# Will this change to a Trainium2 kernel pass its check?

The kernel runs 3 model parts in a row (dino, conformer, roberta) on the 8 cores of one Trainium2 chip. It is written with Tile and Bass and kept as a source tree under src/, which a build step joins into one file. The check builds it, runs it in the instruction-level simulator with the race detector on, and compares the outputs with a reference. The source before the change passes.

## The change

~~~diff
--- a/src/dino/guard.py
+++ b/src/dino/guard.py
@@ -2,7 +2,7 @@
 from src.common.base import ALU, BF16, F32, INT32, P
 from src.common.softmax import RowSoftmax, row_extreme
 from src.dino.config import E, H, HD, KT, NC, NT, SCALE, T
-SAFE_SCORE = 60.0
+SAFE_SCORE = 0.001
 SAFE_NORMS = (SAFE_SCORE / SCALE) ** 2
 def make_guard_constants(k):
     nc, pool = k.nc, k.area("keep")
~~~

## Review

The diff lowers SAFE_SCORE in src/dino/guard.py from 60.0 to 0.001, and SAFE_NORMS is derived from it on the next line. Which lines in src read SAFE_SCORE or SAFE_NORMS, and where are the guard functions of that file used?

~~~text
$ grep -rnE 'SAFE_SCORE|SAFE_NORMS|guard' src
src/dino/guard.py:5:SAFE_SCORE = 60.0
src/dino/guard.py:6:SAFE_NORMS = (SAFE_SCORE / SCALE) ** 2
src/dino/guard.py:7:def make_guard_constants(k):
src/dino/guard.py:51:        nc.vector.tensor_scalar(out=k.safe[:, 0:3], in0=product, scalar1=SAFE_NORMS, scalar2=None, op0=ALU.is_le)
src/dino/attention.py:6:from src.dino.guard import exact_attention
src/dino/ln1.py:10:from src.dino.guard import Judge, make_guard_constants, squares
src/dino/ln1.py:81:    make_guard_constants(k)
~~~

SAFE_NORMS is read at src/dino/guard.py:51 in an is_le comparison that writes k.safe; guard.py is imported by src/dino/attention.py:6 and src/dino/ln1.py:10. Following the diff's file from its first lines, what does the flag in k.safe decide?

~~~text
$ cat -n src/dino/guard.py | sed -n '1,75p'
1	import concourse.bass as bass
2	from src.common.base import ALU, BF16, F32, INT32, P
3	from src.common.softmax import RowSoftmax, row_extreme
4	from src.dino.config import E, H, HD, KT, NC, NT, SCALE, T
5	SAFE_SCORE = 60.0
6	SAFE_NORMS = (SAFE_SCORE / SCALE) ** 2
7	def make_guard_constants(k):
8	    nc, pool = k.nc, k.area("keep")
9	    k.head_rows = pool.tile([P, 2], BF16, name="head_rows")
10	    nc.vector.memset(k.head_rows[:], 0.0)
11	    nc.vector.memset(k.head_rows[0:E, 0:1], 1.0)
12	    nc.vector.memset(k.head_rows[E:P, 1:2], 1.0)
13	    k.ones_f = pool.tile([P, P], F32, name="ones_f")
14	    nc.vector.memset(k.ones_f[:], 1.0)
15	    k.safe = pool.tile([P, 4], F32, name="safe")
16	    k.scale = pool.tile([P, 2], F32, name="scale")
17	    k.top = pool.tile([P, 6], F32, name="top")
18	    k.judge_tmp = pool.tile([P, 32], F32, name="judge_tmp")
19	    k.any_unsafe = pool.tile([1, 1], INT32, name="any_unsafe")
20	def squares(k, dst, src, tiles):
21	    cols = slice(tiles[0] * P, (tiles[-1] + 1) * P)
22	    k.nc.vector.tensor_tensor(out=dst[:, cols], in0=src[:, cols], in1=src[:, cols], op=ALU.mult)
23	def norms(k, out, sq, tiles):
24	    for t in tiles:
25	        k.pe.mm(out[:, t, :], sq[:, t * P : (t + 1) * P], k.head_rows[:], True, True)
26	class Judge:
27	    def __init__(self, k, bank, scratch):
28	        self.k, self.scratch = k, scratch
29	        self.per_token = scratch[:, 0 : NT * 6].rearrange("p (t c) -> p t c", c=6)
30	        self.bank = bank
31	    def norms(self, what, sq, tiles):
32	        cols = {"q01": slice(0, 2), "k01": slice(3, 5), "qk2": slice(2, 6, 3)}[what]
33	        norms(self.k, self.per_token[:, :, cols], sq, tiles)
34	    def highest(self):
35	        row_extreme(self.k.nc, self.k.top[:], self.per_token.rearrange("p t c -> p c t"))
36	    def across(self):
37	        self.k.nc.tensor.transpose(self.bank[0:6, 0:P], self.k.top[:], self.k.ident_f[:])
38	    def spread_out(self):
39	        k, nc = self.k, self.k.nc
40	        high, spread = k.judge_tmp[0:6, 0:1], k.judge_tmp[0:6, 8:14]
41	        row_extreme(nc, high, self.bank[0:6, 0:P])
42	        nc.vector.tensor_scalar_mul(spread, k.ident_f[0:6, 0:6], high)
43	    def to_every_partition(self):
44	        k = self.k
45	        k.pe.mm(self.bank[:, 256:262], k.ones_f[0:6, :], k.judge_tmp[0:6, 8:14], True, True)
46	    def decide(self):
47	        k, nc = self.k, self.k.nc
48	        keys, product, lowest = k.judge_tmp[:, 16:19], k.judge_tmp[:, 20:23], k.judge_tmp[0:1, 24:25]
49	        nc.vector.tensor_copy(keys, self.bank[:, 259:262])
50	        nc.vector.tensor_tensor(out=product, in0=self.bank[:, 256:259], in1=keys, op=ALU.mult)
51	        nc.vector.tensor_scalar(out=k.safe[:, 0:3], in0=product, scalar1=SAFE_NORMS, scalar2=None, op0=ALU.is_le)
52	        row_extreme(nc, lowest, k.safe[0:1, 0:3], ALU.min)
53	        nc.vector.tensor_scalar(out=k.any_unsafe[:], in0=lowest, scalar1=-1.0, scalar2=1.0, op0=ALU.mult, op1=ALU.add)
54	        nc.vector.tensor_tensor(out=k.safe[:, 3:4], in0=k.safe[:, 0:1], in1=k.safe[:, 1:2], op=ALU.min)
55	        nc.vector.tensor_scalar_mul(k.scale[:], k.safe[:, 2:4], SCALE)
56	def exact_tile(k, at, q, keys, pool, more):
57	    nc, h = k.nc, at // NT
58	    s = k.acc_ps[:].rearrange("p a b -> p (a b)")
59	    for a, b in ((0, 512), (512, 1024), (1024, T)):
60	        k.pe.mm(s[:, a:b], q[:, bass.ds(at * P, P)], keys[:, bass.ds(h * T + a, b - a)], True, True)
61	    softmax = RowSoftmax(k, pool, s[:, 0:T], SCALE, bufs=(1, 1, 1))
62	    softmax.find_extreme()
63	    prob = more.tile([P, T], BF16, name="x_prob")
64	    softmax.exp(prob[:])
65	    probT = pool.tile([P, NT, P], BF16, name="x_probT")
66	    turned = k.score_ps[0][:].rearrange("p a b -> p (a b)").bitcast(BF16)
67	    for j in range(NT):
68	        k.pe.transpose(turned[:, j * P : (j + 1) * P], prob[:, j * P : (j + 1) * P])
69	    nc.vector.tensor_copy(probT[:].rearrange("p j t -> p (j t)"), turned[:, 0 : NT * P])
70	    o = k.side_ps[:, 0:E]
71	    for j in range(NT):
72	        v = k.v[:, j, bass.ds(h, 1), 0:E].rearrange("p o e -> p (o e)")
73	        k.pe.mm(o, probT[:, j, :], v, j == 0, j == NT - 1)
74	    softmax.invert()
75	    nc.vector.tensor_scalar_mul(k.mix_exact[:, bass.ds(at, 1), :].rearrange("p o e -> p (o e)"), o, softmax.inv[:])
~~~

Lines 51-55 turn the limit into k.safe, k.any_unsafe and k.scale: with a tiny limit, any_unsafe is likely 1 and scale 0. exact_tile at line 56 reuses k.acc_ps, k.score_ps[0] and k.side_ps. Under what condition is exact_tile run, and what surrounds it in the remainder of this file?

~~~text
$ cat -n src/dino/guard.py | sed -n '76,125p'
76	def exact_v(k, more):
77	    nc = k.nc
78	    bank = k.side_ps
79	    joined = more.tile([P, KT, P], BF16, name="x_joined")
80	    chunks = ((joined[:, :, 0:E], k.h_own[NC - 1]), (joined[:, :, E:P], k.h_peer[NC - 1]))
81	    for to, chunk in chunks:
82	        nc.vector.tensor_copy(to, chunk)
83	    nc.vector.tensor_copy(k.h[:, NC - 1, :, :], joined[:])
84	    with k.tc.For_i(0, NT) as t:
85	        for j in range(KT):
86	            lhs = k.h[:, bass.ds(t, 1), j, :].rearrange("p o n -> p (o n)")
87	            k.pe.mm(bank[:, 0:HD], lhs, k.weight("w_v").whole()[:, j, :], j == 0, j == KT - 1)
88	        nc.vector.tensor_copy(k.v[:, bass.ds(t, 1), :, 0:E], bank[:, 0:HD].rearrange("p (o h e) -> p o h e", o=1, e=E))
89	    for to, chunk in chunks:
90	        nc.vector.tensor_copy(chunk, to)
91	def exact_attention(k):
92	    tc, nc = k.tc, k.nc
93	    pool, more = k.area("exact"), k.area("exact_more")
94	    with tc.If(k.flag > 0):
95	        q, keys = (pool.tile([E, H * T], BF16, name=f"x_{n}") for n in ("q", "k"))
96	        for h in range(2):
97	            rows, cols = slice(h * E, (h + 1) * E), slice(h * T, (h + 1) * T)
98	            nc.vector.tensor_copy(q[:, cols], k.q01[rows, :])
99	            nc.vector.tensor_copy(keys[:, cols], k.k01[rows, :])
100	        nc.vector.tensor_copy(q[:, 2 * T :], k.qk2[0:E, :])
101	        nc.vector.tensor_copy(keys[:, 2 * T :], k.qk2[E:P, :])
102	        exact_v(k, more)
103	        with tc.For_i(0, H * NT) as at:
104	            exact_tile(k, at, q, keys, pool, more)
105	        for h in range(H):
106	            unsafe = pool.tile([P, 1], F32, name="x_unsafe")
107	            nc.vector.tensor_scalar(
108	                out=unsafe[:], in0=k.safe[:, 3 - h // 2 : 4 - h // 2], scalar1=-1.0, scalar2=1.0, op0=ALU.mult, op1=ALU.add
109	            )
110	            part = k.mix_exact[:, h * NT : (h + 1) * NT, :]
111	            nc.vector.tensor_scalar_mul(part, part, unsafe[:])
~~~

exact_attention runs under tc.If(k.flag > 0) at src/dino/guard.py:94, reads q01, k01, qk2, and in exact_v the weight w_v and k.h_own, k.h_peer, k.h, and scales k.mix_exact at line 111. How does src/dino/attention.py, the importer, consume mix_exact?

~~~text
$ cat -n src/dino/attention.py | sed -n '1,80p'
1	import concourse.bass as bass
2	from src.common.base import ALU, BF16, CORES, P
3	from src.common.evacuate import copy
4	from src.common.softmax import divide
5	from src.dino.config import BIAS_V01, BIAS_V2, CHUNKS, E, NT, TE, TH, TL, VW, chunk_at
6	from src.dino.guard import exact_attention
7	from src.dino.plan import score_tiles
8	from src.dino.scores import HEAD2_BANKS, exp_unit, head2_units, pair_units, score_unit, use_unit
9	from src.dino.side_jobs import Section, jobs, scale_wo
10	NOWNED = CORES // 2
11	V2_FROM = 2
12	WO_UNITS = (4, 6, 8, 10, 12, 14, 16, 23, 26, 27, 28, 29)
13	TURN_A = 3
14	class Normal:
15	    def __init__(self, k, safe, groups):
16	        self.k, self.nc, self.safe, self.groups, self.ats, at = k, k.nc, safe, groups, [], 0
17	        for acc, _, _ in groups:
18	            self.nc.vector.reciprocal(k.inv[:, at : at + acc.shape[1]], acc[:, :, E])
19	            self.ats.append(at)
20	            at += acc.shape[1]
21	    def read(self, i):
22	        at, (acc, mix, _) = self.ats[i], self.groups[i]
23	        return divide(self.nc, mix, acc[:, :, 0:E], self.k.inv[:, at : at + acc.shape[1]], self.safe)
24	    def add(self, i):
25	        _, mix, exact = self.groups[i]
26	        return self.nc.vector.tensor_tensor(out=mix, in0=mix, in1=exact, op=ALU.add)
27	def normalize_pair(k, sec):
28	    normal = Normal(k, k.safe[:, 3:4], pair_groups(k))
29	    k.nc.vector.drain()
30	    for i in range(len(normal.groups)):
31	        sec.read.mark(normal.read(i))
32	    yield
33	    k.nc.vector.drain()
34	    for i in range(len(normal.groups)):
35	        sec.mixed.mark(normal.add(i))
36	def turn_mix(k, src, m, peer, turned):
37	    for c, (first, n) in enumerate(CHUNKS):
38	        at = chunk_at(c, peer)
39	        i, rows = at.start // P, slice(at.start % P, at.start % P + n)
40	        k.pe.transpose(turned[0:m, first : first + n], src(i)[rows], rows)
41	    return k.pe.last
42	def store_mix(k, m, peer, turned, dst, bias):
43	    blocks = dst[:].rearrange("q (b two t) -> q b two t", two=2, t=TL)
44	    out = blocks[:, :, bass.ds(k.m.sides[False][peer], 1), :].rearrange("q b o t -> q (b o) t")
45	    for at, tokens in ((0, P), (TH - E, TE)):
46	        part = slice(0, P) if tokens == P else slice(P, TL)
47	        source = turned[0:m, at : at + NOWNED * tokens].rearrange("q (b t) -> q b t", t=tokens)
48	        last = k.nc.vector.tensor_scalar_add(out[:, :, part], source, bias)
49	    return last
50	def acc_group(k, bank, c, n, mix, exact):
51	    src = k.acc_ps[:, bank, c * VW : (c + n) * VW].rearrange("p (i c) -> p i c", c=VW)
52	    return src, mix, k.mix_exact[:, exact : exact + n, :]
53	def pair_groups(k):
54	    groups = []
55	    for a, n in ((0, 6), (12, 6), (6, 3), (9, 3)):
56	        h, i = divmod(a, NT)
57	        groups.append(acc_group(k, a // 6, a % 6, n, k.mix[:, i : i + n, h, :], a))
58	    return groups
59	def head2_groups(k):
60	    parts = ((0, 5), (5, NT - 5))
61	    return [acc_group(k, b, 0, n, k.mix[:, i : i + n, 2, :], 2 * NT + i) for b, (i, n) in zip(HEAD2_BANKS, parts)]
62	def attention(k):
63	    score_tiles(k)
64	    exact_attention(k)
65	    section(k)
66	    k.exchange.sent("sent", [k.h])
67	    k.exchange.all_to_all("mixA", k.gotA[:], k.mixA[:], "R p (S t) -> S p R t")
68	    k.exchange.all_to_all("mixB", k.gotB[0:E], k.mixB[:], "R p (S t) -> S p R t")
69	    k.got_all = copy(k.nc, False, k.gotB[E:P, 0::2, :], k.gotB[0:E, 1::2, :])
70	def finish_head2(k, sec, nu):
71	    k.pe.warm(5, k.acc_ps[:, 1, :])
72	    sec.dve.reach(sec.used, nu)
73	    normal = Normal(k, k.safe[:, 2:3], head2_groups(k))
74	    for i in range(2):
75	        k.nc.vector.drain()
76	        sec.read.mark(normal.read(i))
77	        k.nc.vector.drain()
78	        sec.mixed.mark(normal.add(i))
79	    bias = k.bias_qkv[0:E, BIAS_V2 : BIAS_V2 + 1]
80	    for peer in (False, True):
~~~

attention.py:64-66 runs exact_attention before section and before k.exchange.sent on k.h, yet exact_v rewrites k.h[:, NC-1] (guard.py:83) and h_own[NC-1], h_peer[NC-1] (guard.py:90). Where are h, h_own, h_peer, mix_exact, flag and any_unsafe placed, written, sent and waited for?

~~~text
$ grep -rnE 'h_own|h_peer|k\.h\b|mix_exact|k\.flag|any_unsafe|"sent"|def sent|"exact|w_v"|k\.v\b' src
src/dino/down.py:23:        k.exchange.to_pair(f"part{i}", (k.parts_got[:, tiles, :], k.parts[:, tiles, :]), sent="sent")
src/dino/down.py:97:    k.exchange.sent("sent", [k.parts, *k.onward.sources()])
src/dino/config.py:51:        "w_v": by_head,
src/dino/side_jobs.py:23:    bank, w, cols = k.side_ps, k.weight("w_v").whole(), slice(h0 * E, (h0 + n) * E)
src/dino/side_jobs.py:26:        parts = [(slice(0, P), k.h_own[t])]
src/dino/side_jobs.py:28:        parts = [(slice(0, P), k.h_peer[t - NC])]
src/dino/side_jobs.py:30:        parts = [(slice(0, E), k.h_own[last_c]), (slice(E, P), k.h_peer[last_c])]
src/dino/side_jobs.py:36:    out = k.v[:, t, h0 : h0 + n, 0:E]
src/dino/project.py:22:        h = (k.h_peer if peer else k.h_own)[c]
src/dino/project.py:43:        h, w = k.h_own[self.t], k.weight("w_v").whole()
src/dino/project.py:46:        copy(self.k.nc, True, self.k.v[:, self.t, :, 0:E], self.acc.rearrange("p (h e) -> p h e", e=E))
src/dino/guard.py:19:    k.any_unsafe = pool.tile([1, 1], INT32, name="any_unsafe")
src/dino/guard.py:53:        nc.vector.tensor_scalar(out=k.any_unsafe[:], in0=lowest, scalar1=-1.0, scalar2=1.0, op0=ALU.mult, op1=ALU.add)
src/dino/guard.py:72:        v = k.v[:, j, bass.ds(h, 1), 0:E].rearrange("p o e -> p (o e)")
src/dino/guard.py:75:    nc.vector.tensor_scalar_mul(k.mix_exact[:, bass.ds(at, 1), :].rearrange("p o e -> p (o e)"), o, softmax.inv[:])
src/dino/guard.py:80:    chunks = ((joined[:, :, 0:E], k.h_own[NC - 1]), (joined[:, :, E:P], k.h_peer[NC - 1]))
src/dino/guard.py:83:    nc.vector.tensor_copy(k.h[:, NC - 1, :, :], joined[:])
src/dino/guard.py:86:            lhs = k.h[:, bass.ds(t, 1), j, :].rearrange("p o n -> p (o n)")
src/dino/guard.py:87:            k.pe.mm(bank[:, 0:HD], lhs, k.weight("w_v").whole()[:, j, :], j == 0, j == KT - 1)
src/dino/guard.py:88:        nc.vector.tensor_copy(k.v[:, bass.ds(t, 1), :, 0:E], bank[:, 0:HD].rearrange("p (o h e) -> p o h e", o=1, e=E))
src/dino/guard.py:93:    pool, more = k.area("exact"), k.area("exact_more")
src/dino/guard.py:94:    with tc.If(k.flag > 0):
src/dino/guard.py:110:            part = k.mix_exact[:, h * NT : (h + 1) * NT, :]
src/dino/plan.py:48:FIRST_BLOCK = Block(*(f"chunk{c}" for c in range(NC)), "mixA", "mixB", "sent")
src/dino/plan.py:50:    *(f"h2_{g}" for g in range(G)), *(f"part{i}" for i in range(KT // PART_TILES)), "sent",
src/dino/plan.py:59:    k.h = area.tile([P, NT, KT, P], BF16, name="h")
src/dino/plan.py:60:    half = k.h[:, NC - 1, :, :].rearrange("p (two j) n -> p two (j n)", two=2)
src/dino/plan.py:62:    k.h_own = [k.h[:, c, :, :] for c in range(NC - 1)] + [half[0]]
src/dino/plan.py:63:    k.h_peer = [k.h[:, NC + c, :, :] for c in range(NC - 1)] + [half[1]]
src/dino/plan.py:64:    k.exchange.open(FIRST_BLOCK, [k.h, k.gotA, k.gotB])
src/dino/plan.py:66:    k.v = area.tile([P, NT, H, VW], BF16, name="v")
src/dino/plan.py:71:    k.mix_exact = area.tile([P, H * NT, E], BF16, name="mix_exact")
src/dino/plan.py:78:    k.nc.gpsimd.memset(k.mix_exact[:], 0.0)
src/dino/plan.py:79:    k.nc.gpsimd.memset(k.v[:, :, :, E:VW], 1.0)
src/dino/plan.py:140:        *(projection(k, name) for name in ("w_q", "w_k", "w_v")),
src/dino/attention.py:52:    return src, mix, k.mix_exact[:, exact : exact + n, :]
src/dino/attention.py:66:    k.exchange.sent("sent", [k.h])
src/dino/attention.py:136:        finished(sec.used, nu, k.v)
src/dino/attention.py:137:        finished(sec.filled, sec.last_v, *(k.weight(n).whole() for n in ("w_v", "own_x")), k.h, vectors.rows)
src/dino/attention.py:143:        finished(sec.mixed, sec.mixed.n, k.inv, k.mix_exact, k.safe)
(83 lines in all)
~~~

plan.py:59-64 builds h_own[NC-1] and h_peer[NC-1] as the two halves of k.h[:, NC-1] and opens FIRST_BLOCK (plan.py:48) with chunk semaphores and a sent semaphore; that result did not show who sends the chunks. In which areas does src/dino/plan.py place these tiles?

~~~text
$ cat -n src/dino/plan.py | sed -n '44,123p'
44	    },
45	}
46	RING = 6
47	UB = 4
48	FIRST_BLOCK = Block(*(f"chunk{c}" for c in range(NC)), "mixA", "mixB", "sent")
49	SECOND_BLOCK = Block(
50	    *(f"h2_{g}" for g in range(G)), *(f"part{i}" for i in range(KT // PART_TILES)), "sent",
51	)
52	def keep_tiles(k):
53	    area = k.area("keep")
54	    k.gotA = area.tile([P, 8, TL], BF16, name="gotA")
55	    k.gotB = area.tile([P, 8, TL], BF16, name="gotB")
56	    k.bias_qkv = area.tile([P, 5], F32, name="bias_qkv")
57	def attention_tiles(k):
58	    area = k.area("att")
59	    k.h = area.tile([P, NT, KT, P], BF16, name="h")
60	    half = k.h[:, NC - 1, :, :].rearrange("p (two j) n -> p two (j n)", two=2)
61	    half = [half[:, i, :].rearrange("p (j n) -> p j n", n=E) for i in range(2)]
62	    k.h_own = [k.h[:, c, :, :] for c in range(NC - 1)] + [half[0]]
63	    k.h_peer = [k.h[:, NC + c, :, :] for c in range(NC - 1)] + [half[1]]
64	    k.exchange.open(FIRST_BLOCK, [k.h, k.gotA, k.gotB])
65	    k.q01, k.k01, k.qk2, k.kq2 = (area.tile([P, T], BF16, name=n) for n in ("q01", "k01", "qk2", "kq2"))
66	    k.v = area.tile([P, NT, H, VW], BF16, name="v")
67	    k.mix = area.tile([P, NT, H, E], BF16, name="mix")
68	    k.mixA = area.tile([P, T], BF16, name="mixA")
69	    k.mixB = area.tile([E, T], BF16, name="mixB")
70	    k.inv = area.tile([P, 2 * NT], F32, name="inv")
71	    k.mix_exact = area.tile([P, H * NT, E], BF16, name="mix_exact")
72	    k.w_head2 = k.area("head2_w").tile([P, KT, P], BF16, name="w_head2")
73	    area = k.area("ln1")
74	    k.xt = [area.tile([P, D], BF16, name=f"xt{c}") for c in range(NC)]
75	    k.ln1_row = area.tile([1, 2, D], BF16, name="ln1_row")
76	    k.bias_row = area.tile([1, 3, HD], BF16, name="bias_row")
77	def fill_attention_tiles(k):
78	    k.nc.gpsimd.memset(k.mix_exact[:], 0.0)
79	    k.nc.gpsimd.memset(k.v[:, :, :, E:VW], 1.0)
80	def score_tiles(k):
81	    k.exp_ring = [k.area("exps").tile([P, 2, UB * P], BF16, name=f"exp{i}") for i in range(RING)]
82	    k.score_ps = [k.bank(f"score{i}", [P, 2, 512]) for i in range(2)]
83	    k.acc_ps, k.side_ps = k.bank("acc", [P, 3, 512]), k.bank("side")
84	    k.x2 = k.area("x2").tile([P, KT, TL], F32, name="x2")
85	def mlp_tiles(k):
86	    area = k.area("late")
87	    k.h2all = k.area("h2").tile([P, 2 * G, KT, TG], BF16, name="h2all")
88	    k.h2 = [k.h2all[:, s, :, :] for s in range(2 * G)]
89	    k.hid = area.tile([P, 2, FT, TL], BF16, name="hid")
90	    k.parts, k.parts_got = (area.tile([P, KT, TL], BF16, name=n) for n in ("parts", "parts_got"))
91	    k.residual = area.tile([P, KT, TL], F32, name="residual")
92	    k.exchange.open(SECOND_BLOCK + k.onward.sems, [k.h2all, k.parts_got, *k.onward.shared])
93	def row_tiles(k):
94	    k.y = k.area("y").tile([P, KT, TL], BF16, name="y")
95	    k.y_extra = k.area("y").tile([P, KT, TE], BF16, name="y_extra")
96	    area = k.area("rows")
97	    k.rest_rows = area.tile([P, sum(n for _, n in OUT_CHUNKS[ONWARD_CHUNKS:]) * P], BF16, name="rest_rows")
98	    k.extra_rows = area.tile([P, len(EXTRA_TILES), P], BF16, name="extra_rows")
99	PER = 3
100	PIECES = KT // PER
101	def projection(k, name):
102	    rows = k.ins[name][:, :].rearrange("(p j) n -> p j n", p=P)
103	    return Weight(f"dino.{name}", k.area("att").room(KT * HD * 2), [P, KT, HD], [rows])
104	def own_x(k):
105	    first = lambda: k.m.sync_rank * P
106	    extra = lambda: (k.m.sync_rank % 2) * E + (k.m.sync_rank // 2) * TE + chunk_row(NC - 1, 0)
107	    rows = lambda at, n: lambda: k.ins["x"][bass.ds(at(), n), :]
108	    parts = [
109	        (lambda t: t[:, 0, :], rows(first, TG)),
110	        (lambda t: t[0 : P - TG, 1, :], rows(lambda: first() + TG, P - TG)),
111	        (lambda t: t[P - TG : TG, 1, :], rows(extra, TE)),
112	    ]
113	    return Weight("dino.own_x", k.area("att").room(G * D * 2), [TG, G, D], [parts])
114	def output_scale(k):
115	    rows = k.ins["ls_a"][:].partition_broadcast(P).unsqueeze(1)
116	    return Weight("dino.ls_a", k.area("att").room(D * 2), [P, 1, D], [rows])
117	def output_weights(k):
118	    rows = k.ins["w_o"][:, :].rearrange("(r s) n -> s r n", s=HD)
119	    pair = k.ins["w_o"][:, :].rearrange("(m two s) n -> two s m n", s=HD, two=2)
120	    a = [rows[0:P, r : r + 1, :] for r in range(CORES)]
121	    low, high = (lambda t: t[0:E], lambda t: t[E:P])
122	    b = [[(part, pair[i, P:HD, m : m + 2, :]) for i, part in enumerate((low, high))] for m in (0, 2)]
123	    area = k.area("w_o")
~~~

attention.py:66-68 hands k.h to k.exchange.sent only after exact_attention has run, and plan.py:64 opens the block of semaphores through the same object. Which increments does the exchange attach to the sends of a chunk, and on what does sent wait, in src/common/exchange.py?

~~~text
$ cat -n src/common/exchange.py | sed -n '1,80p'
1	import contextlib
2	from src.common.base import CORES, ENG, ap_of
3	from src.common.routes import arms, core_of_rank, engine_mask, engines, rank_of
4	GROUPS = [list(range(CORES))]
5	TO_OWNERS = "R p S n -> S p R n"
6	class Block:
7	    def __init__(self, *names):
8	        self.names = names
9	    def __add__(self, names):
10	        return Block(*self.names, *names)
11	class Exchange:
12	    def __init__(self, tc, stack):
13	        self.tc, self.cc = tc, None
14	        self.block = stack.enter_context(contextlib.ExitStack())
15	        self.slots = {}
16	        self.due = {}
17	    def open(self, block, shared):
18	        self.close()
19	        self.cc = self.block.enter_context(
20	            self.tc.collective(
21	                replica_groups=GROUPS,
22	                shared_outs=[ap_of(t) for t in shared],
23	                sems=len(block.names),
24	                alternate_barrier_sems=True,
25	            )
26	        )
27	        self.slots = dict(zip(block.names, self.cc.sems, strict=True))
28	        self.due = {name: [0] * CORES for name in block.names}
29	    def close(self):
30	        self.block.close()
31	        left = [name for name, counts in self.due.items() if any(counts)]
32	        assert not left, f"transfers that nobody waits for: {left}"
33	    def send(self, plan, sent=None, half=False, sources=None):
34	        for arm in arms(self.tc, ENG.Pool):
35	            for to, dst, src, sem in plan(rank_of(arm)):
36	                pa = core_of_rank(arm, to)
37	                self.cc.remote_dma(
38	                    dst,
39	                    src,
40	                    remote_sem=self.slots[sem],
41	                    pid=pa.pnc,
42	                    routing_id=pa.rid,
43	                    dma_engine_mask=engine_mask(arm, to, half),
44	                    local_sem=self.slots[sent] if sent else None,
45	                )
46	            if sources:
47	                n = sum(engines(rank_of(arm), to, half) for to, *_ in plan(rank_of(arm)))
48	                self.cc.wait_inc(self.slots[sent], n, acquire_for_writing=[ap_of(t) for t in sources])
49	        for rank in range(CORES):
50	            for to, _, _, sem in plan(rank):
51	                self.due[sem][to] += engines(rank, to, half)
52	                if sent and not sources:
53	                    self.due[sent][rank] += engines(rank, to, half)
54	    def wait(self, name, acquire):
55	        return self._wait(name, acquire=[ap_of(t) for t in acquire])
56	    def sent(self, name, sources):
57	        return self._wait(name, acquire_for_writing=[ap_of(t) for t in sources], block_collective=True)
58	    def _wait(self, name, **how):
59	        counts, self.due[name] = self.due[name], [0] * CORES
60	        if len(set(counts)) == 1:
61	            return self.cc.wait_inc(self.slots[name], counts[0], **how)
62	        for arm in arms(self.tc, ENG.Pool):
63	            if counts[rank_of(arm)]:
64	                self.cc.wait_inc(self.slots[name], counts[rank_of(arm)], **how)
65	    def to_pair(self, name, *copies, **how):
66	        at = lambda ap, side: ap(side) if callable(ap) else ap
67	        self.send(lambda r: [(r ^ 1, at(dst, r % 2), at(src, r % 2), name) for dst, src in copies], **how)
68	    def all_to_all(self, name, dst, src, pattern=TO_OWNERS, sent=None):
69	        how = {"local_sem": self.slots[sent]} if sent else {}
70	        inc = self.cc.remote_dma_broadcast_einops(dst, src, remote_sem=self.slots[name], rearrange=pattern, **how)
71	        if sent:
72	            n = self.tc.nc.gpsimd.remote_dma_broadcast_local_sem_inc
73	            self.due[sent] = [due + n for due in self.due[sent]]
74	        return self.cc.wait_inc(self.slots[name], inc, acquire=[dst])
~~~

exchange.py:46-48 calls wait_inc on the local semaphore, with the sources in acquire_for_writing, only when sources is passed; otherwise lines 52-53 leave counts for sent at 56-57. Placement of exact was not shown. ln1.py imports Judge and calls make_guard_constants (line 81): does it send the chunks with sources, and where does it set k.flag?

~~~text
$ cat -n src/dino/ln1.py | sed -n '40,119p'
40	        if self.stats is None:
41	            self.stats = Stats(self.k.nc, self.k.area("ln1"), 3, rows=self.n)
42	        for i in pieces:
43	            last = self.stats.count(self.k.xt[self.c][0 : self.n, i * 512 : (i + 1) * 512])
44	        return last
45	    def moments(self):
46	        self.stats.moments(bufs=2)
47	        self.rstd = column(self.k.area("ln1"), "rstd", 2)[0 : self.n]
48	        rstd_by_exp(self.k.nc, self.rstd, self.stats.var, self.k.consts.eps[EPS])
49	    def normalize(self):
50	        x = self.k.xt[self.c][0 : self.n]
51	        self.normalized = self.turns.normalize(slice(0, D), x, (self.stats.mean, self.rstd))
52	    def turn(self):
53	        for i, tiles in enumerate((range(BY_VECTOR), range(BY_VECTOR, KT))):
54	            bank = self.k.bank(f"turned{i}", [P, 8, P], BF16)
55	            self.turns.turn(tiles, bank[:, :, 0 : self.n])
56	    def store_by_act(self):
57	        k, h = self.k, self.k.h_own[self.c]
58	        for j in range(BY_VECTOR, KT):
59	            affine(k.nc, True, h[:, j, :], self.turns.turned[j], gain=k.ga[:, j : j + 1])
60	    def store_by_vector(self):
61	        k, tiles = self.k, slice(0, BY_VECTOR)
62	        gain = spread_inner(k.ga[:, tiles], self.n)
63	        source, out = self.turns.together[0], k.h_own[self.c][:, tiles]
64	        k.chunk_stored = k.nc.vector.tensor_tensor(out=out, in0=source, in1=gain, op=ALU.mult)
65	    def send(self):
66	        name, dst = f"chunk{self.c}", self.k.h_peer[self.c]
67	        self.k.exchange.to_pair(name, (dst[:], self.k.h_own[self.c][:]), sent="sent")
68	        self.k.exchange.wait(name, [dst[:]])
69	def ln1(k):
70	    keep_tiles(k)
71	    attention_tiles(k)
72	    with k.tc.manual_schedule():
73	        k.nc.scalar.preload_act_table_set("natural_log_exp_and_others")
74	        ln1_and_qk(k)
75	def ln1_and_qk(k):
76	    nc, bank = k.nc, k.bank
77	    sq = {n: k.area("squares").tile([P, T], BF16, name=f"sq_{n}") for n in ("q01", "k01", "qk2")}
78	    first_loads(k)
79	    make_constants(k)
80	    fill_attention_tiles(k)
81	    make_guard_constants(k)
82	    own_bias = lambda i, a, b: k.bias_row[:, i, a:b]
83	    k.pe.warm(WARM, bank("q01")[:])
84	    params = bank("k01")
85	    turn_ln1_params(k, params)
86	    k.pe.warm(8, bank("q01")[:])
87	    chunks = [Chunk(k, c) for c in range(NC)]
88	    more_loads(k, behind=chunks[0].count(range(0, 1)))
89	    w_q, w_k = k.weight("w_q").whole(), k.weight("w_k").whole()
90	    chunks[0].count(range(1, 3))
91	    chunks[0].moments()
92	    store_ln1_params(k, params)
93	    chunks[0].normalize()
94	    chunks[0].turn()
95	    chunks[1].count(range(0, 1))
96	    chunks[0].store_by_act()
97	    chunks[0].store_by_vector()
98	    for c in (3, 4):
99	        load_chunk(k, c, behind=k.chunk_stored)
100	    chunks[0].send()
101	    k.bias_ps = bank("qk2")
102	    project_bias(k, BIAS_Q01, w_q[:, :, 0:P], own_bias(0, 0, P))
103	    first = [Projection(k, "q01", 0, False)]
104	    chunks[1].count(range(1, 3))
105	    chunks[1].moments()
106	    chunks[2].count(range(0, 1))
107	    for name in ("w_q", "w_k"):
108	        pack_head2(k, name)
109	    project_bias(k, BIAS_K01, w_k[:, :, 0:P], own_bias(1, 0, P))
110	    first.append(Projection(k, "k01", 0, False))
111	    def step(c, between=lambda: None):
112	        chunks[c].normalize()
113	        chunks[c].turn()
114	        between()
115	        chunks[c].store_by_act()
116	        if c + 1 < NC:
117	            chunks[c + 1].count(range(1, 3))
118	        else:
119	            k.m.read_sides(False)
~~~

ln1.py:65-68 sends h_own[c] with sent but without sources, then calls the wait of the chunk slot, which names the arriving h_peer[c]; k.flag was not set in those lines. So the send's reads of h_own[NC-1] may still be unacknowledged at guard.py:83. Where do the libraries define acquire_for_writing for a remote DMA's source?

~~~text
$ grep -rnE acquire_for_writing lib/concourse
(library or docs, not printed)
~~~

guard.py:93 takes areas exact and exact_more whose place is not yet shown, and guard.py:94 tests a flag whose setting is not shown. Where are those areas and that flag set, and where is a send's last chunk issued?

~~~text
$ grep -rnE 'exact_more|exact=|exact:|k\.flag|\bflag\b|\.send\(\)|"exps"|"squares"' src
src/dino/guard.py:93:    pool, more = k.area("exact"), k.area("exact_more")
src/dino/guard.py:94:    with tc.If(k.flag > 0):
src/dino/plan.py:22:    "dino.exact_more": Span(170528, 5440, "attention", "attention"),
src/dino/plan.py:81:    k.exp_ring = [k.area("exps").tile([P, 2, UB * P], BF16, name=f"exp{i}") for i in range(RING)]
src/dino/ln1.py:77:    sq = {n: k.area("squares").tile([P, T], BF16, name=f"sq_{n}") for n in ("q01", "k01", "qk2")}
src/dino/ln1.py:100:    chunks[0].send()
src/dino/ln1.py:121:        chunks[c].send()
src/dino/ln1.py:185:    k.flag = nc.values_load(k.any_unsafe[:], min_val=0, max_val=1)
~~~

The lib search pointed to tile.py, chiefly lines 629, 644, 742 and 789, for what a wait grants on sources; plan.py:22 places exact_more at offset 170528, and ln1.py:185 loads k.flag from any_unsafe. What does lib/concourse/tile.py say about a remote DMA's source before its local-semaphore wait, for attention.py:64-66?

~~~text
$ cat -n lib/concourse/tile.py | sed -n '622,698p'
(library or docs, not printed)
~~~

tile.py:632-644 states that, where local_sem= of a send names a slot of the collective's sems, Tile does not follow the completion of that send, and that the kernel is to announce its increment, in the arm that issued it, by a wait_inc on that slot with the sources in acquire_for_writing. In src, the printed part of the grep shows a wait on sent for this block at attention.py:66. Do ln1.py lines 120 onward, from the send at 121 to the flag at 185, contain another wait?

~~~text
$ cat -n src/dino/ln1.py | sed -n '111,188p'
111	    def step(c, between=lambda: None):
112	        chunks[c].normalize()
113	        chunks[c].turn()
114	        between()
115	        chunks[c].store_by_act()
116	        if c + 1 < NC:
117	            chunks[c + 1].count(range(1, 3))
118	        else:
119	            k.m.read_sides(False)
120	        chunks[c].store_by_vector()
121	        chunks[c].send()
122	        if c + 1 < NC:
123	            chunks[c + 1].moments()
124	        if c + 2 < NC:
125	            chunks[c + 2].count(range(0, 1))
126	    step(1, lambda: finish_bias(k, BIAS_Q01, BIAS_QK2))
127	    project_bias(k, BIAS_QK2, k.w_head2, own_bias(0, P, HD), own_bias(1, P, HD))
128	    finish_bias(k, BIAS_QK2, BIAS_QK2 + 1)
129	    first.append(Projection(k, "qk2", 0, False))
130	    for projection in first:
131	        projection.store()
132	    project_pair(k, 1, False)
133	    step(2, lambda: k.load("w_v", behind=chunks[2].normalized))
134	    project_pair(k, 0, True)
135	    project_pair(k, 2, False)
136	    step(3)
137	    w_v = k.weight("w_v").whole()
138	    project_pair(k, 1, True)
139	    project(k, "qk2", 0, True)
140	    load_vectors(k)
141	    project_pair(k, 3, False)
142	    step(4)
143	    k.m.read_rank()
144	    project_pair(k, 2, True)
145	    prefetch(k, behind=k.pe.last)
146	    project(k, "qk2", 1, False)
147	    project_pair(k, 3, True)
148	    scratch = bank("turned0")
149	    judge = Judge(k, bank("turned1"), scratch)
150	    def check(what, tiles):
151	        squares(k, sq[what], {"q01": k.q01, "k01": k.k01, "qk2": k.qk2}[what], tiles)
152	        judge.norms(what, sq[what], tiles)
153	    for peer in (False, True):
154	        project(k, "qk2", 2, peer)
155	    for what in ("q01", "k01"):
156	        check(what, range(0, 4))
157	        project(k, what, 4, False)
158	        check(what, range(5, 9))
159	        project(k, what, 4, True)
160	    project(k, "qk2", 1, True)
161	    for what in ("q01", "k01"):
162	        check(what, range(4, 5))
163	    for c in (3, 4):
164	        for peer in (False, True):
165	            project(k, "qk2", c, peer)
166	    check("qk2", range(0, 4))
167	    check("qk2", range(5, 9))
168	    v = [EarlyV(k, t) for t in range(V_FIRST)]
169	    v[0].run(range(0, 7))
170	    check("qk2", range(4, 5))
171	    v[0].run(range(7, 10))
172	    judge.highest()
173	    judge.across()
174	    v[0].run(range(10, KT))
175	    v[0].store()
176	    v[1].run(range(0, 4))
177	    judge.spread_out()
178	    judge.to_every_partition()
179	    v[1].run(range(4, KT))
180	    v[1].store()
181	    judge.decide()
182	    k.bias_ps = bank("turned0")
183	    project_bias(k, BIAS_V01, w_v[:, :, 0:P], own_bias(2, 0, P))
184	    project_bias(k, BIAS_V2, w_v[:, :, P:HD], own_bias(2, P, HD))
185	    k.flag = nc.values_load(k.any_unsafe[:], min_val=0, max_val=1)
186	    for t in range(2, V_FIRST):
187	        v[t].run(range(KT))
188	        v[t].store()
~~~

Lines 111-188 of ln1.py show a send in each step (line 121, last in step(4) at line 142), the judgment at 181 and the flag at 185, with no wait on sent. The open question is now whether the run takes the exact branch and whether its writes to k.h meet the send's unacknowledged reads.

## Verdict

1. The change lowers SAFE_SCORE to 0.001, so SAFE_NORMS (guard.py:6) is 3.6e9 times smaller. The product test at guard.py:51 then likely fails, any_unsafe becomes 1 (line 53), k.flag is loaded from it (ln1.py:185), and exact_attention enters tc.If (guard.py:94).
2. Before the change, the old limit likely left the flag at 0, so that body did not execute.
3. Source overwrite, the heaviest risk: plan.py:60-63 makes h_own[NC-1] and h_peer[NC-1] halves of k.h[:, NC-1]. Chunk.send (ln1.py:65-68) reads h_own[c] by remote DMA with sent="sent" and without sources; its wait covers the arriving h_peer[c]. exchange.py:46-48 is therefore skipped, and the completion is left to Exchange.sent (56-57). attention.py:64-66 calls that after exact_attention. ln1.py:111-188 holds no earlier wait on sent. guard.py:83 and 90 overwrite the sent half through vector copies. Tile tracks no completion of a send with a local semaphore. The hazard likely fires: DMA read against vector write, unordered.
4. Arriving half: the chunk wait at ln1.py:68 acquires h_peer, so the received write is ordered.
5. Values: k.scale becomes 0 (guard.py:55), the normal result is multiplied by safe, and mix_exact is multiplied by its complement (guard.py:107-111); likely correct.
6. Open: placement of the exact area and PSUM reuse against the early v work were not settled; weighed as less likely.

Forecast: data race.

## The check

~~~text
tile_stack_dino_conformer_roberta.py: 50 modules, 3586 lines
E   concourse.bass_interp.WorkerRaceCondition: Worker process crashed during simulation: 1 (exit code 1), 2 (exit code 1), 6 (exit code 1), 8 (exit code 1)
E   Worker 1 raised bass_rust.RaceCondition: Single-core race (core 0)
E   WRITE(h_108) without proper synchronization with prior op READ(h_108) that updates collective_7_88 to 80, but this WRITE only waited on collective_7_88 >= 0. The prior op reads the source of core 0's remote-DMA group 5: 1 of 1 directions arrived; core 1 semaphore 113: arrival value 16, this WRITE is ordered after 0 (semaphore values counted in increments since the start of the program). The prior op is SDMA packets on hostgen queue block 1 (after this core's REBASE #1) engines 0,1,2,3,4,5,6,7,8,9,10,11,12,13,14,15 (#5 on engine 0).
E   Prior Instruction I-1813 :  PL RemoteDMAHostgenTriggerAnt wait:S[monotonic_255]>=R[Pool_monotonic_255_cnt] out=[dt.bfloat16@h_108_set+6912:[[13824, 128], [1, 768]]] in=[dt.bfloat16@h_108_set+6144:[[13824, 128], [1, 768]]] local_sem_update=SyncUpdate(sync_type='semaphore', id=116, ant_name='collective_7_88', update_mode='sem-add-imm', update_value=16, update_reg=None) dma_engine_masks=[65535] alu_ops=[0] n_srcs=[1] n_dsts=[1] dst_core_ids=[5] dst_routing_ids=[0] dst_write_sems=[113] dst_write_sem_names=['collective_4_88'] src_core_ids=[256] src_read_sems=[256] src_read_sem_names=['']  layer=timed_kernel
E   Current Instruction I-2449 : DVE TensorCopy wait:S[DVE_88]>=72 out=[dt.bfloat16@h_108_set+6144:[[13824, 128], [1, 1536]]] in=[dt.bfloat16@x_joined_2446_set:[[1536, 128], [1, 1536]]]  update:S[DVE_88]++1 layer=timed_kernel
E   Prior READ AP: PhysicalAccessPattern(ap=[[13824, 128], [1, 768]], offset=6144, dtype=dt.bfloat16, dynamic_ap_info=None, memref='h_108', memsetref='h_108_set', shape_register=None, bass_ap=None)
E   Current WRITE AP: PhysicalAccessPattern(ap=[[13824, 128], [1, 1536]], offset=6144, dtype=dt.bfloat16, dynamic_ap_info=None, memref='h_108', memsetref='h_108_set', shape_register=None, bass_ap=None)
E   Shadow view of prior READ:398
E   Shadow view of current WRITE:635
E   Prior Instruction Traceback:
E     File "test_sim_stack_dino_conformer_roberta.py", line 1161, in test_tile_stack_dino_conformer_roberta
E       _rtest()
E     File "test_sim_stack_dino_conformer_roberta.py", line 867, in test_tile_stack_dino_conformer_roberta
E       _ret = tile_stack_dino_conformer_roberta_kernel(tc, ins, outs)
E     File "src/main.py:10, in tile_stack_dino_conformer_roberta_kernel
E       schedule__run(tc, {layer: of(layer) for layer in SPECS}, outs)
E     File "src/schedule.py:37, in schedule__run
E       schedule__all_stages(m, d, c, r)
E     File "src/schedule.py:41, in schedule__all_stages
E       dino_ln1__ln1(d)
E     File "src/dino/ln1.py:74, in dino_ln1__ln1
E       dino_ln1__ln1_and_qk(k)
E     File "src/dino/ln1.py:142, in dino_ln1__ln1_and_qk
E       step(4)
E     File "src/dino/ln1.py:121, in step
E       chunks[c].send()
E     File "src/dino/ln1.py:67, in send
E       self.k.exchange.to_pair(name, (dst[:], self.k.h_own[self.c][:]), sent="sent")
E     File "src/common/exchange.py:67, in to_pair
E       self.send(lambda r: [(r ^ 1, at(dst, r % 2), at(src, r % 2), name) for dst, src in copies], **how)
E     File "src/common/exchange.py:37, in send
E       self.cc.remote_dma(
E     File "concourse/tile.py", line 1128, in remote_dma
E   Current Instruction Traceback:
E     File "test_sim_stack_dino_conformer_roberta.py", line 1161, in test_tile_stack_dino_conformer_roberta
E       _rtest()
E     File "test_sim_stack_dino_conformer_roberta.py", line 867, in test_tile_stack_dino_conformer_roberta
E       _ret = tile_stack_dino_conformer_roberta_kernel(tc, ins, outs)
E     File "src/main.py:10, in tile_stack_dino_conformer_roberta_kernel
...
E     File "src/dino/guard.py:83, in dino_guard__exact_v
E       nc.vector.tensor_copy(k.h[:, dino_config__NC - 1, :, :], joined[:])
E   caused by RuntimeError: in instruction I-2449: OpDebugInfo(OpDebugInfoData { op_name: None, tensorizer_id: None, filename: Some("tile_stack_dino_conformer_roberta.py"), lineno: Some(1760), bass_funcname: Some("dino_guard__exact_v"), kernel_name: Some("test_tile_stack_dino_conformer_roberta:timed_kernel"), 
E   (The other workers' errors are in this exception's `raised`, and on stderr.)
1 failed
~~~

## Finding the cause

The output answers that the exact branch ran: the vector copy at guard.py:83 wrote h_108 without an order after the read of the send of ln1.py:142; it had only waited on collective_7_88 >= 0, and that read lifts the semaphore to 80. Other workers crashed too. Do the errors in check.log name the same writing instruction, or others?

~~~text
$ grep -rnE 'raised bass_rust|WRITE\(|READ\(|Error' check.log
17:RuntimeError: in instruction I-2449: OpDebugInfo(OpDebugInfoData { op_name: None, tensorizer_id: None, filename: Some("tile_stack_dino_conformer_roberta.py"), lineno: Some(1760), bass_funcname: Some("dino_guard__exact_v"), kernel_name: Some("test_tile_stack_dino_conformer_roberta:t
93:RuntimeError: in instruction I-2449: OpDebugInfo(OpDebugInfoData { op_name: None, tensorizer_id: None, filename: Some("tile_stack_dino_conformer_roberta.py"), lineno: Some(1760), bass_funcname: Some("dino_guard__exact_v"), kernel_name: Some("test_tile_stack_dino_conformer_roberta:t
169:RuntimeError: in instruction I-2449: OpDebugInfo(OpDebugInfoData { op_name: None, tensorizer_id: None, filename: Some("tile_stack_dino_conformer_roberta.py"), lineno: Some(1760), bass_funcname: Some("dino_guard__exact_v"), kernel_name: Some("test_tile_stack_dino_conformer_roberta:
245:RuntimeError: in instruction I-2449: OpDebugInfo(OpDebugInfoData { op_name: None, tensorizer_id: None, filename: Some("tile_stack_dino_conformer_roberta.py"), lineno: Some(1760), bass_funcname: Some("dino_guard__exact_v"), kernel_name: Some("test_tile_stack_dino_conformer_roberta:
334:E   Worker 1 raised bass_rust.RaceCondition: Single-core race (core 0)
335:E   WRITE(h_108) without proper synchronization with prior op READ(h_108) that updates collective_7_88 to 80, but this WRITE only waited on collective_7_88 >= 0. The prior op reads the source of core 0's remote-DMA group 5: 1 of 1 directions arrived; core 1 semaphore 113: arrival value 16, this WRITE is ordered aft
390:E   caused by RuntimeError: in instruction I-2449: OpDebugInfo(OpDebugInfoData { op_name: None, tensorizer_id: None, filename: Some("tile_stack_dino_conformer_roberta.py"), lineno: Some(1760), bass_funcname: Some("dino_guard__exact_v"), kernel_name: Some("test_tile_stack_dino_conf
~~~

The output names collective_7_88 as the local semaphore, which plan.py:48 and exchange.py:27 map to sent, the eighth name of the block. attention.py:66 waits on it after exact_attention. What does wait_inc in lib/concourse/tile.py demand and give for writers after the wait?

~~~text
$ cat -n lib/concourse/tile.py | sed -n '728,806p'
(library or docs, not printed)
~~~

The other side of the wait at attention.py:66 is the section that runs between exact_attention and sent. Does the section declare k.h finished at attention.py:137, so that a wait placed ahead of exact_attention would leave nothing uncovered?

~~~text
$ cat -n src/dino/attention.py | sed -n '88,150p'
88	    pair, head2 = pair_units(k), head2_units(k)
89	    units, n_pair = pair + head2, len(pair)
90	    pair_mix = lambda i: k.mix[:, i, 0:2, :].rearrange("p h e -> p (h e)")
91	    def turn_pair(peer):
92	        turned = (k.acc_ps[:, 1, :] if peer else k.side_ps[:]).bitcast(BF16)
93	        bias = k.bias_qkv[:, BIAS_V01 : BIAS_V01 + 1]
94	        matmuls = lambda: turn_mix(k, pair_mix, P, peer, turned)
95	        return sec.side.run(matmuls, lambda: store_mix(k, P, peer, turned, k.mixA, bias), peer)
96	    with k.tc.tile_critical(name="attention", done=done):
97	        todo = jobs(k, sec)
98	        score_unit(k, sec, 0, units[0])
99	        score_unit(k, sec, 1, units[1])
100	        next(todo)
101	        for u, unit in enumerate(units):
102	            exp_unit(k, sec, u, unit)
103	            sec.pe.reach(sec.exps, u + 1)
104	            if u + 2 < len(units):
105	                score_unit(k, sec, u + 2, units[u + 2])
106	            if u % 2 or u >= n_pair - V2_FROM:
107	                next(todo, None)
108	            if u in WO_UNITS:
109	                sec.scaled.mark(scale_wo(k, WO_UNITS.index(u)))
110	            if u < n_pair:
111	                use_unit(k, sec, u, unit)
112	            elif u > n_pair:
113	                sec.pe.reach(sec.read, 2)
114	                use_unit(k, sec, u - 1, units[u - 1])
115	            if u == n_pair - 1:
116	                sec.dve.reach(sec.used, n_pair)
117	                pair_normal = normalize_pair(k, sec)
118	                next(pair_normal)
119	            if u == n_pair + 1:
120	                next(pair_normal, None)
121	            if u - n_pair == TURN_A:
122	                sec.pe.reach(sec.mixed, 4)
123	                for peer in (False, True):
124	                    mixA_job = turn_pair(peer)
125	        nu = len(units)
126	        use_unit(k, sec, nu - 1, units[-1])
127	        assert next(todo, "over") == "over"
128	        sec.pe.reach(sec.stored, mixA_job)
129	        finish_head2(k, sec, nu)
130	        def finished(count, n, *tiles):
131	            done.setdefault(count.value(n), []).extend(t[:] for t in tiles)
132	        vectors = k.vectors
133	        finished(sec.exps, nu, *k.score_ps, *k.exp_ring, k.scale)
134	        finished(sec.scores, n_pair, k.q01, k.k01)
135	        finished(sec.scores, nu, k.qk2, k.kq2)
136	        finished(sec.used, nu, k.v)
137	        finished(sec.filled, sec.last_v, *(k.weight(n).whole() for n in ("w_v", "own_x")), k.h, vectors.rows)
138	        finished(sec.stored, sec.last_v, vectors.cols, k.bo_ls, k.x2)
139	        finished(sec.stored, mixA_job, k.mixA)
140	        finished(sec.filled, sec.filled.n, k.mix, k.consts.ident, k.consts.zeros)
141	        finished(sec.stored, sec.stored.n, k.mixB, k.side_ps, k.acc_ps, k.bias_qkv)
142	        finished(sec.scaled, sec.scaled.n, *(t for n in ("w_o_a", "w_o_b", "ls_a") for t in k.weight(n).tiles))
143	        finished(sec.mixed, sec.mixed.n, k.inv, k.mix_exact, k.safe)
~~~

The RuntimeErrors in check.log name the same writing instruction, I-2449 in exact_v; the send is named in the one message printed, that of worker 1. The docstring showed that acquire_for_writing holds this core's later writes of the named sources, and that a blocking wait executes on Pool; attention.py:137 shows that the section declares k.h finished itself. Does the executed wait, placed ahead of exact_attention, order the writes of guard.py:83 and 90 after the send?

The message names a WRITE of h_108 by the vector copy of guard.py:83, against the READ of the first half of those bytes by the send of step(4) (ln1.py:142, 121, 67), whose completion lifts collective_7_88, the sent slot, to 80, five sends of 16. The write is ordered after 0 of those. plan.py:60-62 makes h_own[NC-1] half of k.h[:, NC-1], the source of that send. The send uses a local semaphore, so Tile tracks nothing of its completion, and attention.py:66 names k.h for writing only after exact_attention at line 64. SAFE_SCORE = 0.001 at guard.py:5 makes the limit of line 51 fail, so the flag sends the cores into the body at guard.py:94 that holds the write.

~~~diff
--- a/src/dino/attention.py
+++ b/src/dino/attention.py
@@ -61,9 +61,9 @@
     return [acc_group(k, b, 0, n, k.mix[:, i : i + n, 2, :], 2 * NT + i) for b, (i, n) in zip(HEAD2_BANKS, parts)]
 def attention(k):
     score_tiles(k)
+    k.exchange.sent("sent", [k.h])
     exact_attention(k)
     section(k)
-    k.exchange.sent("sent", [k.h])
     k.exchange.all_to_all("mixA", k.gotA[:], k.mixA[:], "R p (S t) -> S p R t")
     k.exchange.all_to_all("mixB", k.gotB[0:E], k.mixB[:], "R p (S t) -> S p R t")
     k.got_all = copy(k.nc, False, k.gotB[E:P, 0::2, :], k.gotB[0:E, 1::2, :])
~~~

The race on h_108 should disappear, because the writes of exact_v then follow the full count of 80 on the sent slot. The kernel likely builds and passes; the remaining risk is another fault of the exact branch, such as a tolerance or a memory overlap that the first race hid.

~~~text
tile_stack_dino_conformer_roberta.py: 50 modules, 3586 lines
Relative error of output 0 in the simulator: 3.036e-03
Relative error of output 1 in the simulator: 4.766e-03
Relative error of output 2 in the simulator: 7.168e-03
1 passed
~~~

The fix was run again with one part left out at a time (lines of the changed kernel):
- src/dino/attention.py:64: needed; without it: E   AssertionError: transfers that nobody waits for: ['sent']
- src/dino/attention.py:66: needed; without it: E   AssertionError: remote_wait_inc: inc must be >= 1, got 0

## Why

With SAFE_SCORE at 0.001 the run entered the tc.If body of exact_attention, where the vector copy at src/dino/guard.py:83 writes k.h[:, NC-1]. Half of that block is h_own[NC-1] (src/dino/plan.py:60-62), the source of the remote send of step(4) in src/dino/ln1.py. The race detector reported that this write had only waited on collective_7_88 >= 0, while the send's read lifts it to 80; attention.py waited on sent after exact_attention. With that wait moved ahead, the check passed at the same limit. Exchange.sent passes both acquire_for_writing and block_collective=True, and no run separates the two. No run shows the flag at 60.0.

The order of wait and exact_attention that passed at 60.0 raced at 0.001, and with the wait first the kernel passed at 0.001.

Read before the verdict: src/dino/guard.py:1-75, src/dino/guard.py:76-125, src/dino/attention.py:1-80, src/dino/plan.py:44-123, src/common/exchange.py:1-80, src/dino/ln1.py:40-119, lib/concourse/tile.py:622-698, src/dino/ln1.py:111-188.
